# Will this change to a Trainium2 kernel pass its check?

The kernel runs 4 model parts in a row (deberta, vae, musicgen, opt350) on the 8 cores of one Trainium2 chip. It is written with Tile and Bass and kept as a source tree under src/, which a build step joins into one file. The check builds it, runs it in the instruction-level simulator with the race detector on, and compares the outputs with a reference. The source before the change passes.

## The change

~~~diff
--- a/src/deberta/ffn.py
+++ b/src/deberta/ffn.py
@@ -75,7 +75,7 @@
             ready.append(residual(k, s, m, bank, "b_down", d.x1, d))
         s.pe.last(*d.w_down, *d.hid)
         squared = square(k, s, d.work, d.sq, PARTS, centre(k, s, d.z, d.zb, d.work, 6, ready, PARTS))
-        dve.after(*deviation(k, s, d.sq, d.stat[:], 7, PARTS, squared, lambda: keep_warm(k, 5, 11)))
+        dve.after(*deviation(k, s, d.sq, d.stat[:], 7, PARTS, squared, lambda: keep_warm(k, 5, 20)))
         c, y = own(d.work[:]), own(d.y0T[:])
         spread = own(d.stat[:].unsqueeze(1)).to_broadcast([128, 2, *c.shape[2:]])
         rooted = [dve.up(nc.vector.tensor_tensor(c[:, b:b + 2], c[:, b:b + 2], spread, ALU.mult)) for b in (0, 2)]
--- a/src/musicgen/attention.py
+++ b/src/musicgen/attention.py
@@ -73,7 +73,7 @@
         s.act.last(m.hT, m.small, k.mp.cols, k.consts.eps, k.arena.psum, m.kT, m.s, m.p, m.soft)
 def to_memory(k, m):
     with k.sections.open("m_cross") as s:
-        keep_warm(k, 7, 12)
+        keep_warm(k, 7, 4)
         ready = normed(k, s, m, "c", project_out(k, s, m.got[0], m.w["o"], 12))
         kept = list(project(k, s, m, ready, ((4, "cq", m.qT, False),)))
         attend(k, s, m, m.ckT, m.cv, m.mix[1], False, kept)
--- a/src/schedule.py
+++ b/src/schedule.py
@@ -21,7 +21,7 @@
 from src.opt350 import layer as opt350
 from src.opt350.config import VECTORS as OPT_VECTORS
 from src.opt350.plan import Plan as OptPlan
-from src.vae import conv, edges
+from src.vae import conv, edges, fuse
 from src.vae import layer as vae
 from src.vae import output as vae_output
 from src.vae.config import VECTORS as VAE_VECTORS
@@ -52,19 +52,25 @@
         for p in (k.vp, k.mp, k.op):
             p.turn(7)
         turn_back.finish(k, d)
+        fuse.first(k, e)
+        turn_back.turn(k, d)
         k.stream.hold(e.norms[0].got[:])
         musicgen.load(k, m, "o")
     def second():
         k.stream.hold(e.norms[1].got[:])
-        opt350.load(k, o, "k_past", "v_past")
+        opt350.load(k, o, "k_past")
     def third():
         k.stream.hold(e.got_x[:])
-        musicgen.load(k, m, "co", "up", "down")
+        musicgen.load(k, m, "co")
+        opt350.load(k, o, "v_past")
+        musicgen.load(k, m, "up")
     return first, second, third
 def beside_musicgen(k, d, m, o, only):
     def first():
+        memory.keys_and_values(k, m)
         opt_attention.turn_keys(k, o, 0)
         k.stream.hold(m.got[0][:])
+        musicgen.load(k, m, "down")
         opt350.load(k, o, "up")
     def second():
         opt_attention.turn_keys(k, o, 1)
@@ -98,8 +104,6 @@
         vae.run(k, e, d.y0T, beside_vae(k, d, e, m, o))
         opt_attention.clear(k, o)
         only = dict(cond=nc.sync.partition_id() == 0)
-        turn_back.turn(k, d)
-        memory.keys_and_values(k, m)
         opt_attention.turn_keys(k, o, 2)
         k.stream.hold(e.rows[:])
         opt350.load(k, o, "q", "k", "v", "o")
--- a/src/vae/layer.py
+++ b/src/vae/layer.py
@@ -16,7 +16,6 @@
         x.gather_each(4, lambda r: got[0][:, r, :], v.norms[0].pay[:])
         tables.load(k, tables.SILU)
         beside[0]()
-        fuse.first(k, v)
         conv.prepare(k, v)
         conv.first(k, v, y0T)
         x.gather(0, got[1][:], v.norms[1].pay[:])
~~~

## Review

The diff moves fuse.first, turn_back.turn and memory.keys_and_values into the beside callbacks and reorders several loads in src/schedule.py. This look asks what order the calls in src/schedule.py have before the change, and what run and beside_vae enclose.

~~~text
$ cat -n src/schedule.py | sed -n '28,107p'
28	from src.vae.plan import Plan as VaePlan
29	class Kernel:
30	    def __init__(self, tc, ins, outs, stack):
31	        self.tc, self.nc, self.ins, self.outs = tc, tc.nc, ins, outs
32	        self.arena = Arena(tc, stack)
33	        self.consts = Consts(self.nc, self.arena, 0)
34	        self.sections = Sections(tc, self.nc, self.arena.psum)
35	        self.stream = Stream(tc, self.nc.sync, "stream", 12)
36	        self.start = Stream(tc, self.nc.scalar, "start", 5)
37	        self.side = Stream(tc, self.nc.gpsimd, "side", 4)
38	    def read_index(self):
39	        self.rank_g = self.nc.gpsimd.partition_id()
40	        self.parity_g = self.rank_g % 2
41	def params(k, stream, layer, prefix, names, slot):
42	    vectors = [(n, k.ins[prefix + n] if n != "time" else k.ins[prefix + n][0, :]) for n in names]
43	    return Params(k, layer, vectors, PARAMS + 512 * slot, stream)
44	def small_loads(k):
45	    k.consts.load_rest(k.stream)
46	    k.vp = params(k, k.stream, "v", "vae_", VAE_VECTORS, 1)
47	    k.mp = params(k, k.stream, "m", "musicgen_", MUSICGEN_VECTORS, 2)
48	    k.op = params(k, k.stream, "o", "opt350_", OPT_VECTORS, 3)
49	def beside_vae(k, d, e, m, o):
50	    def first():
51	        k.consts.cast()
52	        for p in (k.vp, k.mp, k.op):
53	            p.turn(7)
54	        turn_back.finish(k, d)
55	        k.stream.hold(e.norms[0].got[:])
56	        musicgen.load(k, m, "o")
57	    def second():
58	        k.stream.hold(e.norms[1].got[:])
59	        opt350.load(k, o, "k_past", "v_past")
60	    def third():
61	        k.stream.hold(e.got_x[:])
62	        musicgen.load(k, m, "co", "up", "down")
63	    return first, second, third
64	def beside_musicgen(k, d, m, o, only):
65	    def first():
66	        opt_attention.turn_keys(k, o, 0)
67	        k.stream.hold(m.got[0][:])
68	        opt350.load(k, o, "up")
69	    def second():
70	        opt_attention.turn_keys(k, o, 1)
71	        k.stream.hold(m.got[1][:])
72	        deberta.store_output(k, d, only)
73	    def third():
74	        k.stream.hold(m.got_tail[:])
75	        opt350.load(k, o, "down")
76	    return first, second, third
77	def last_stores(k, m, e, only):
78	    vae_output.store_output(k, e, only)
79	    musicgen_output.store(k, m)
80	def run(tc, ins, outs):
81	    with ExitStack() as stack:
82	        stack.enter_context(tc.manual_schedule())
83	        k = Kernel(tc, ins, outs, stack)
84	        nc = k.nc
85	        d, e, m, o = DebertaPlan(k.arena), VaePlan(k.arena), MusicgenPlan(k.arena), OptPlan(k.arena)
86	        k.read_index()
87	        k.consts.load_eye(k.start)
88	        deberta_load.first(k, d)
89	        keep_warm(k, 4, 7, k.consts.ones)
90	        tables.load(k, tables.LN_EXP)
91	        k.dp = params(k, k.side, "d", "deberta_", DEBERTA_VECTORS, 0)
92	        deberta.project_and_mix(k, d, lambda: small_loads(k))
93	        vae.load(k, e, "c1", "c2", *"kvqo")
94	        k.dp.turn(7)
95	        edges.load(k, e)
96	        heads = lambda: musicgen.load(k, m, "mem", "ck", "cv", "q", "k", "v", "cq")
97	        deberta.feed_forward(k, d, heads, conv.tokens, e.norms[0].pay)
98	        vae.run(k, e, d.y0T, beside_vae(k, d, e, m, o))
99	        opt_attention.clear(k, o)
100	        only = dict(cond=nc.sync.partition_id() == 0)
101	        turn_back.turn(k, d)
102	        memory.keys_and_values(k, m)
103	        opt_attention.turn_keys(k, o, 2)
104	        k.stream.hold(e.rows[:])
105	        opt350.load(k, o, "q", "k", "v", "o")
106	        homes = [deberta.home(d), vae_output.home(e)]
107	        musicgen.run(k, m, e.rows, o.xT, homes, beside_musicgen(k, d, m, o, only))
~~~

src/schedule.py shows memory.keys_and_values at line 102, ahead of musicgen.run at 107; the change puts it in the first callback of beside_musicgen. This look asks which engines and tiles memory.keys_and_values uses, in the module that schedule.py line 102 names.

~~~text
$ cat -n src/musicgen/memory.py | sed -n '1,50p'
1	from src.common.gemm import accumulate
2	from src.musicgen.config import MB, T
3	def keys_and_values(k, m):
4	    nc = k.nc
5	    with k.sections.open("m_memory") as s:
6	        ps = k.arena.bank_bf(1)[:, 0:MB * T].rearrange("p (a t) -> p a t", t=T)
7	        for a in range(MB):
8	            mm = nc.tensor.transpose(ps[:, a, :], m.mem[:, 128 * a:128 * a + 128], k.consts.eye[:])
9	        s.dve.after(s.pe, s.pe.up(mm))
10	        s.pe.after(s.dve, s.dve.up(nc.vector.tensor_copy(m.memT[:], ps)))
11	        out = k.arena.bank(2)
12	        accumulate(nc, out[:, 0:T], [(m.w["ck"][:, a, :], m.memT[:, a, :]) for a in range(MB)])
13	        s.dve.after(s.pe, s.pe.up(accumulate(nc, out[:, 128:256], [(m.memT[:, a, :], m.w["cv"][:, a, :]) for a in range(MB)])))
14	        s.dve.up(nc.vector.tensor_copy(m.ckT[:], out[:, 0:T]))
15	        s.dve.up(nc.vector.tensor_copy(m.cv[:], out[:, 128:256]))
16	        s.pe.last(m.mem, m.memT, m.w["ck"], m.w["cv"], k.consts.eye, k.arena.psum)
17	        s.dve.last(m.memT, m.ckT, m.cv, k.arena.psum)
~~~

The moved call memory.keys_and_values now sits in the first callback that schedule.py line 107 hands to musicgen.run. This look asks where src/musicgen/layer.py calls the callbacks in relation to to_memory, which the diff also touches.

~~~text
$ cat -n src/musicgen/layer.py | sed -n '1,60p'
1	from src.common.exchange import Exchange
2	from src.musicgen import attention, mlp, output
3	def load(k, m, *names):
4	    for n in names:
5	        if n == "mem":
6	            k.stream.load(m.mem, (m.mem[:], k.ins["musicgen_mem"][:, :]))
7	        else:
8	            k.stream.rows(m.w[n], k.ins["musicgen_w_" + n][:, :])
9	def run(k, m, source, xT, homes, beside):
10	    with Exchange(k, [m.got[0][:], m.got[1][:], m.got_tail[:], m.got_rows[:], *(h[0] for h in homes)], 4 + len(homes)) as x:
11	        attention.to_itself(k, m, source)
12	        x.gather(0, m.got[0][:], m.mix[0][:], hold=True)
13	        x.collect(4, homes[:1])
14	        beside[0]()
15	        attention.to_memory(k, m)
16	        x.gather(1, m.got[1][:], m.mix[1][:], hold=True)
17	        x.collect(5, homes[1:])
18	        beside[1]()
19	        mlp.expand(k, m)
20	        x.gather(2, m.got_tail[:], m.tail[:].rearrange("p a t -> p (a t)"), hold=True)
21	        beside[2]()
22	        mlp.contract(k, m)
23	        x.scatter(3, m.got_rows[:], m.part[:], "R (S p) c -> S (R p) c", p=16)
24	    output.take_tail(k, m, xT)
~~~

layer.py lines 14 and 15 put the callback, hence the moved keys_and_values, after gather 0 and before to_memory; memory.py uses PSUM banks 1 and 2 and writes ckT and cv on DVE. This look asks which banks and waits attention.py, the file of the second hunk, uses around to_memory.

~~~text
$ cat -n src/musicgen/attention.py | sed -n '1,80p'
1	from concourse import mybir
2	from src.common import rows
3	from src.common.softmax import soften
4	from src.common.warm import keep_warm
5	from src.musicgen.config import KB, SCALE, T
6	ALU, ACT = mybir.AluOpType, mybir.ActivationFunctionType
7	def project(k, s, m, ready, jobs):
8	    nc = k.nc
9	    for a in range(KB):
10	        s.pe.after(*ready[a])
11	        for bank, w, out, rowwise in jobs:
12	            lhsT, rhs = (m.hT[:, a, :], m.w[w][:, a, :]) if rowwise else (m.w[w][:, a, :], m.hT[:, a, :])
13	            mm = nc.tensor.matmul(k.arena.bank(bank)[:, 0:T], lhsT, rhs, start=a == 0, stop=a == KB - 1)
14	            if a == KB - 1:
15	                s.pe.up(mm)
16	    for i, (bank, w, out, rowwise) in enumerate(jobs):
17	        e = s.dve if i % 2 == 0 else s.act
18	        e.after(s.pe, s.pe.n - len(jobs) + 1 + i)
19	        copy = nc.vector.tensor_copy if i % 2 == 0 else nc.scalar.copy
20	        yield e, e.up(copy(out[:], k.arena.bank(bank)[:, 0:T]))
21	def attend(k, s, m, kT, v, mix, masked, kept):
22	    nc, bank = k.nc, k.arena.bank
23	    pe, dve = s.pe, s.dve
24	    heads = [slice(64 * h, 64 * h + 64) for h in range(2)]
25	    for step in kept[:2]:
26	        pe.after(*step)
27	    scores = [bank(2 + h)[:, 0:T] for h in range(2)]
28	    at = [pe.up(nc.tensor.matmul(scores[h], m.qT[rows_, :], kT[rows_, :], start=True, stop=True)) for h, rows_ in enumerate(heads)]
29	    keep_warm(k, 7, 9)
30	    finished = soften(k, s, scores, m.p, m.soft, SCALE, at, (k.consts.causal32, m.s) if masked else None)
31	    ps = k.arena.bank_bf(6)[:, 0:2 * T].rearrange("p (h t) -> p h t", h=2)
32	    for step in kept[2:]:
33	        pe.after(*step)
34	    for h in range(2):
35	        pe.after(dve, finished[h])
36	        mm = nc.tensor.transpose(ps[:, h, :], m.p[:, h, :], k.consts.eye[:])
37	    dve.after(pe, pe.up(mm))
38	    pe.after(dve, dve.up(nc.vector.tensor_copy(m.pT[:], ps)))
39	    for h, rows_ in enumerate(heads):
40	        mm = nc.tensor.matmul(bank(7)[rows_, 0:T], v[:, rows_], m.pT[:, h, :], start=True, stop=True)
41	    dve.after(pe, pe.up(mm))
42	    dve.up(nc.vector.tensor_copy(mix[:], bank(7)[:, 0:T]))
43	def project_out(k, s, got, w, warm):
44	    steps = []
45	    for n in range(2):
46	        for r in range(8):
47	            mm = k.nc.tensor.matmul(k.arena.bank(n), got[:, r, :], w[:, r, 512 * n:512 * n + 512], start=False, stop=r == 7, skip_group_check=True)
48	        steps.append((s.pe, s.pe.up(mm)))
49	    keep_warm(k, 7, warm)
50	    return steps
51	def normed(k, s, m, which, ready, then=None, between=None):
52	    banks = [k.arena.bank(n) for n in range(2)]
53	    parts = [(x, m.xn[:, 512 * n:512 * n + 512]) for n, x in enumerate(banks)]
54	    return turned(k, s, m, which, rows.normalize(k, s, list(zip(banks, ready)), parts, m.small, then, between))
55	def turned(k, s, m, which, parts, same=False):
56	    return rows.turn(k, s, m.xn, m.hT, k.mp.span("g_" + which, KB), k.mp.span("b_" + which, KB), parts, (2, 3), same)
57	def finish(k, s, m, pe, dve, act):
58	    s.pe.last(m.xn, m.hT, k.consts.eye, k.arena.psum, *pe)
59	    s.dve.last(m.xn, m.hT, m.small, k.mp.cols, k.arena.psum, *dve)
60	    s.act.last(m.xn, m.hT, m.small, k.mp.cols, k.consts.eps, k.arena.psum, *act)
61	def to_itself(k, m, source):
62	    nc = k.nc
63	    with k.sections.open("m_self") as s:
64	        for n in range(2):
65	            nc.tensor.matmul(k.arena.bank(n), k.consts.eye[:], source[:], start=True, stop=True)
66	        keep_warm(k, 7, 6)
67	        parts = rows.normalize(k, s, [(source[:], None)], [(source[:], m.xn[:, 0:512])], m.small)
68	        ready = turned(k, s, m, "a", parts, same=True)
69	        kept = list(project(k, s, m, ready, ((4, "q", m.qT, False), (5, "k", m.kT, False), (6, "v", m.v, True))))
70	        attend(k, s, m, m.kT, m.v, m.mix[0], True, kept)
71	        s.pe.last(source, m.xn, m.hT, k.consts.eye, k.arena.psum, m.w["q"], m.w["k"], m.w["v"], m.qT, m.kT, m.v, m.p, m.pT)
72	        s.dve.last(source, m.xn, m.hT, m.small, k.mp.cols, k.arena.psum, m.qT, m.v, m.s, m.p, m.pT, m.soft, m.mix[0], k.consts.all32)
73	        s.act.last(m.hT, m.small, k.mp.cols, k.consts.eps, k.arena.psum, m.kT, m.s, m.p, m.soft)
74	def to_memory(k, m):
75	    with k.sections.open("m_cross") as s:
76	        keep_warm(k, 7, 12)
77	        ready = normed(k, s, m, "c", project_out(k, s, m.got[0], m.w["o"], 12))
78	        kept = list(project(k, s, m, ready, ((4, "cq", m.qT, False),)))
79	        attend(k, s, m, m.ckT, m.cv, m.mix[1], False, kept)
80	        finish(k, s, m, (m.w["o"], m.w["cq"], m.got[0], m.qT, m.ckT, m.cv, m.p, m.pT),
~~~

attention.py lines 64-65 seed banks 0 and 1 with source, and line 47 accumulates on banks n with start=False in m_cross; memory.py line 6 names bank_bf(1), now called between them. Does bank_bf(1) alias bank(1)?

~~~text
$ grep -rnE 'def (bank|bank_bf|at|place|take|hold|load|rows|open|gather|gather_each|collect|turn_keys|clear)\b|psum|\.bank_bf\(' src
src/opt350/tail.py:37:        s.pe.last(*(o.w[n] for n in "qkvo"), o.xT, o.q_diag, o.kT, o.qk, o.ones, o.p16, o.new, o.v_past, o.pT, o.mix, k.consts.eye, k.consts.all32, k.arena.psum)
src/opt350/tail.py:38:        s.act.last(o.p, o.small, o.pT, k.arena.psum)
src/opt350/tail.py:39:        s.dve.last(o.q, o.k, o.v, o.q_two, o.qk, o.q_diag, o.small, o.p, o.p16, o.new, o.vnew, o.mix, o.xT, o.part[0], k.op.cols, k.consts.all32, k.arena.psum)
src/opt350/tail.py:54:        s.pe.last(o.w["up"], o.w["down"], o.x1b, o.hid, o.got[0], o.zb, o.sq, k.consts.eye, k.consts.ones, k.arena.psum)
src/opt350/tail.py:55:        s.act.last(o.work, o.sq, o.stat, o.hid, k.op.cols, k.consts.eps, k.arena.psum)
src/opt350/tail.py:56:        s.dve.last(o.z, o.zb, o.work, o.stat, o.x1, o.x1b, o.part[1], k.op.cols, k.arena.psum)
src/opt350/tail.py:64:            ps = k.arena.bank_bf(4 + half)[0:B, 0:512]
src/opt350/tail.py:70:        s.pe.last(o.x1b, o.got[1], o.zb, o.sq, k.consts.eye, k.consts.ones, k.arena.psum)
src/opt350/tail.py:71:        s.act.last(o.work, o.sq, o.stat, o.y, k.consts.eps, k.arena.psum)
src/opt350/tail.py:72:        s.dve.last(o.z, o.zb, o.work, o.stat, o.x1b, o.y, k.op.cols, k.arena.psum)
src/opt350/layer.py:3:def load(k, o, *names):
src/opt350/attention.py:7:def clear(k, o):
src/opt350/attention.py:10:def turn_keys(k, o, j):
src/opt350/attention.py:13:        ps = k.arena.bank_bf(3).rearrange("p (i l t) -> p i l t", i=4, l=2)
src/opt350/attention.py:21:        s.pe.last(o.k_past, k.consts.eye, k.arena.psum)
src/opt350/attention.py:22:        s.act.last(o.kT, k.arena.psum)
src/opt350/attention.py:62:    ps = k.arena.bank_bf(5)[:, 0:4 * B].rearrange("p (l c) -> p l c", l=2)
src/deberta/turn_back.py:21:            ps = k.arena.bank_bf(p)[0:HALF, 0:KB * 128]
src/deberta/turn_back.py:26:        s.pe.last(d.y0T, d.y0T_rest, k.arena.psum, k.consts.eye)
src/deberta/turn_back.py:27:        s.act.last(d.y0, k.arena.psum)
src/deberta/attention.py:52:        return self.arena.bank_bf(bank)[:, 0:128 * n].rearrange("p (a t) -> p a t", t=128)
src/deberta/attention.py:77:        ps = self.arena.bank_bf(6)[p0:128, 512:640]
src/deberta/attention.py:89:        ps = self.arena.bank_bf(0)[:, 0:KB * 2 * HALF].rearrange("p (a h t) -> p a h t", h=2, t=HALF)
src/deberta/attention.py:129:        ps = backwards(self.arena.bank_bf(6)[rows, 512:640])
src/deberta/attention.py:162:    a, psum = Attention(k, d), k.arena.psum
src/deberta/attention.py:169:        s.dve.last(d.mixA, d.mix, d.b, *d.s, *d.pT, *d.win, d.small, psum)
src/deberta/attention.py:170:        s.act.last(*d.s, *d.p, *d.pT, d.small, d.b, d.qT[1], psum)
src/deberta/attention.py:172:        s.pe.last(*d.qT, *d.kT, *d.p, *d.pT, d.v, d.mix, d.xT, d.w_qkv[0], k.consts.eye, psum)
src/deberta/attention.py:178:        s.dve.last(d.mixB, d.mix, d.b, *d.pT, d.small, psum)
src/deberta/attention.py:179:        s.act.last(d.s[0], d.p[0], *d.pT, d.small, d.xoT, psum)
src/deberta/attention.py:180:        s.pe.last(*d.p, *d.pT, d.v, d.mix, d.x_own, k.consts.eye, psum)
src/deberta/ffn.py:93:        s.pe.last(d.zb, d.sq, k.arena.psum, k.consts.ones, k.consts.eye)
src/deberta/ffn.py:95:        act.last(d.work, d.sq, d.stat, d.y0T, pay, k.dp.cols, k.consts.eps, k.arena.psum)
src/deberta/ffn.py:96:        dve.last(d.z, d.zb, d.work, d.sq, d.stat, d.x1, d.y0T, pay, k.arena.psum, k.dp.cols)
src/deberta/load.py:26:    def rows(start, span, n):
src/deberta/qkv.py:15:        ps = self.k.arena.bank_bf(i % 4)[:, 0:DIM].rearrange("p (a t) -> p a t", t=128)
src/deberta/qkv.py:38:        ps = self.k.arena.bank_bf(bank)
src/musicgen/output.py:13:        s.pe.last(m.got_tail, k.consts.eye, k.arena.psum)
src/musicgen/output.py:14:        s.dve.last(xT, k.arena.psum)
src/musicgen/output.py:23:        s.pe.last(k.consts.all, m.got_rows, k.arena.psum)
(104 lines in all)
~~~

The diff names loads of down, up, co, k_past and v_past by string; which lines of src/ hold the names and addresses of those weights, and of mem and got_x?

~~~text
$ grep -rnE '"(down|co|up|k_past|v_past|ck)"|self\.(mem|memT|ckT|cv|got_x|w)\b|arena\.(at|take|place|sbuf)|def (__init__)\(self, arena' src
src/opt350/config.py:6:SPEC = {f"opt350_w_{n}": (None, CORES) for n in ("q", "k", "v", "up")}
src/opt350/config.py:7:SPEC |= {f"opt350_b_{n}": (CORES,) for n in ("q", "k", "v", "up")}
src/opt350/config.py:8:SPEC |= {f"opt350_w_{n}": (CORES, None) for n in ("o", "down")}
src/opt350/tail.py:49:            act.after(pe, pe.up(accumulate(nc, ps, [(o.w["up"][:, a, block(b)], o.x1b[:, a, :]) for a in range(KB)])))
src/opt350/tail.py:53:        parts(k, s, o, 1, lambda a: [(o.w["down"][:, b, block(a)], o.hid[:, b, :]) for b in range(HB)], o.x1)
src/opt350/tail.py:54:        s.pe.last(o.w["up"], o.w["down"], o.x1b, o.hid, o.got[0], o.zb, o.sq, k.consts.eye, k.consts.ones, k.arena.psum)
src/opt350/layer.py:5:        if n in ("k_past", "v_past"):
src/opt350/plan.py:5:    def __init__(self, arena):
src/opt350/plan.py:6:        at, o = arena.place, OPT_WEIGHTS
src/opt350/plan.py:7:        self.w = {n: at(f"o_w_{n}", [128, KB, 128], BF, o + 2_048 * i) for i, n in enumerate("qkv")}
src/opt350/plan.py:8:        self.w["o"] = at("o_w_o", [128, DIM], BF, o + 6_144)
src/opt350/plan.py:9:        self.w["up"] = at("o_w_up", [128, KB, HID], BF, o + 8_192)
src/opt350/plan.py:10:        self.w["down"] = at("o_w_down", [128, HB, DIM], BF, OPT_DOWN)
src/deberta/plan.py:5:    def __init__(self, arena):
src/deberta/plan.py:6:        at = arena.place
src/musicgen/config.py:9:SPEC = {f"musicgen_w_{n}": (None, CORES) for n in ("q", "k", "v", "cq", "ck", "cv", "up")} | {"musicgen_w_down": (CORES, None)}
src/musicgen/mlp.py:15:        steps = project_out(k, s, m.got[1], m.w["co"], 4)
src/musicgen/mlp.py:37:                w = m.w["up"][:, a, 128 * b:128 * b + 128]
src/musicgen/mlp.py:45:            mm = accumulate(nc, tail[:, a, :], [(m.w["down"][:, b, 128 * a:128 * a + 128], m.hid[:, b, T - TAIL:T]) for b in range(HB)])
src/musicgen/mlp.py:49:        s.pe.last(m.x, m.xn, m.hT, m.hid, m.got[1], m.w["co"], m.w["up"], m.w["down"], k.consts.eye, k.consts.eye32, k.arena.psum)
src/musicgen/mlp.py:58:            s.dve.after(s.pe, s.pe.up(accumulate(nc, ps, [(m.hid[:, b, :], m.w["down"][:, b, cols]) for b in range(HB)])))
src/musicgen/mlp.py:60:        s.pe.last(m.hid, m.w["down"], k.arena.psum)
src/musicgen/plan.py:5:    def __init__(self, arena):
src/musicgen/plan.py:6:        at, o = arena.place, MUSICGEN_WEIGHTS
src/musicgen/plan.py:7:        self.w = {n: at(f"m_w_{n}", [128, KB, 128], BF, o + 2_048 * i) for i, n in enumerate(("q", "k", "v", "cq"))}
src/musicgen/plan.py:9:        self.w |= {n: at(f"m_w_{n}", [128, MB, 128], BF, o + 1_536 * i) for i, n in enumerate(("ck", "cv"))}
src/musicgen/plan.py:11:        self.w |= {n: at(f"m_w_{n}", [128, KB, DIM], BF, o + 16_384 * i) for i, n in enumerate(("o", "co"))}
src/musicgen/plan.py:13:        self.w["up"] = at("m_w_up", [128, KB, HID], BF, o)
src/musicgen/plan.py:14:        self.mem = at("m_mem", [128, MEM], BF, o + 8_192)
src/musicgen/plan.py:15:        self.memT = at("m_memT", [128, MB, T], BF, o + 9_728)
src/musicgen/plan.py:16:        self.ckT = at("m_ckT", [128, T], BF, o + 11_264)
src/musicgen/plan.py:17:        self.cv = at("m_cv", [128, 128], BF, o + 11_520)
src/musicgen/plan.py:18:        self.w["down"] = at("m_w_down", [128, HB, DIM], BF, MUSICGEN_DOWN)
src/musicgen/memory.py:12:        accumulate(nc, out[:, 0:T], [(m.w["ck"][:, a, :], m.memT[:, a, :]) for a in range(MB)])
src/musicgen/memory.py:16:        s.pe.last(m.mem, m.memT, m.w["ck"], m.w["cv"], k.consts.eye, k.arena.psum)
src/vae/plan.py:13:    def __init__(self, arena):
src/vae/plan.py:14:        at, o = arena.place, VAE_WEIGHTS
src/vae/plan.py:17:        self.w = {n: at(f"v_w_{n}", [128, KB, DIM], BF, o + 4_096 * i) for i, n in enumerate("qkvo")}
src/vae/plan.py:26:        self.got_x = at("v_got_x", [128, 8, KB, MINE], BF, o)
src/schedule.py:59:        opt350.load(k, o, "k_past", "v_past")
(52 lines in all)
~~~

The bank grep did not show whether bank_bf(1) aliases bank(1), and its list was cut at 40 lines; plan.py files place weights through arena.place, with musicgen's down at MUSICGEN_DOWN and opt350's at OPT_DOWN. Which file defines bank, place, MUSICGEN_DOWN, the sections and the stream?

~~~text
$ grep -rnE 'class (Arena|Sections|Stream|Section|Exchange)|def (bank|bank_bf|place|hold|release|open|up|last|after)\(|^[A-Z_]+(DOWN|WEIGHTS|PAST)[A-Z_, ]* ?=|^import.*addresses' src
src/vae/steps.py:6:def place(k, banks, m):
src/common/section.py:6:    def up(self, inst, by=1):
src/common/section.py:10:    def after(self, other, n=None):
src/common/section.py:13:    def last(self, *tensors):
src/common/section.py:17:class Sections:
src/common/section.py:22:    def open(self, name, dma=()):
src/common/section.py:29:class Section:
src/common/arena.py:10:class Arena:
src/common/arena.py:19:    def place(self, name, shape, dtype, offset):
src/common/arena.py:27:    def bank(self, i, n=1):
src/common/arena.py:33:    def bank_bf(self, i, n=1):
src/common/stream.py:1:class Stream:
src/common/stream.py:11:    def hold(self, tensor):
src/common/exchange.py:6:class Exchange:
src/common/map.py:3:VAE_WEIGHTS = 7_936
src/common/map.py:7:OPT_WEIGHTS = DEBERTA_UP
src/common/map.py:8:MUSICGEN_DOWN = OPT_WEIGHTS + 16_384
src/common/map.py:9:DEBERTA_DOWN = DEBERTA_UP + 36_864
src/common/map.py:12:OPT_DOWN = DEBERTA_TOKENS
src/common/map.py:16:MUSICGEN_WEIGHTS = DEBERTA_HEADS
src/build.py:181:    def place(name):
~~~

The grep answered: bank, bank_bf and place are in src/common/arena.py at lines 19-33. This look asks whether bank(1) and bank_bf(1) view the same PSUM bytes.

~~~text
$ cat -n src/common/arena.py | sed -n '1,50p'
1	from bisect import bisect
2	from concourse import mybir
3	BF, F32 = mybir.dt.bfloat16, mybir.dt.float32
4	SIZE = 212_800
5	BANK = 512
6	PARTS = (0, 3, 6)
7	class Psum:
8	    def __init__(self):
9	        self.touched = []
10	class Arena:
11	    def __init__(self, tc, stack):
12	        self.nc = tc.nc
13	        self.base = -(-self.nc.sbuf_base // 64) * 64
14	        slack = self.base - self.nc.sbuf_base
15	        stack.enter_context(self.nc.sbuf_tensor("arena", [128, SIZE + slack], mybir.dt.uint8))
16	        ends = (*PARTS[1:], 8)
17	        self.parts = [stack.enter_context(self.nc.psum_tensor(f"psum{a}", [128, (b - a) * BANK], F32)) for a, b in zip(PARTS, ends)]
18	        self.psum = Psum()
19	    def place(self, name, shape, dtype, offset):
20	        width = mybir.dt.size(dtype) if hasattr(mybir.dt, "size") else {BF: 2, F32: 4}[dtype]
21	        for n in shape[1:]:
22	            width *= n
23	        assert offset % 32 == 0 and 0 <= offset and offset + width <= SIZE, (name, offset, width)
24	        return self.nc.alloc_sbuf_tensor_at(name, shape, dtype, offset=self.base + offset)
25	    def part(self, i):
26	        return self.parts[bisect(PARTS, i) - 1]
27	    def bank(self, i, n=1):
28	        assert self.part(i) is self.part(i + n - 1), (i, n)
29	        at = i - PARTS[bisect(PARTS, i) - 1]
30	        if self.part(i) not in self.psum.touched:
31	            self.psum.touched.append(self.part(i))
32	        return self.part(i)[:, at * BANK:(at + n) * BANK]
33	    def bank_bf(self, i, n=1):
34	        return self.bank(i, n).bitcast(BF)
~~~

The diff moves loads past k.stream.hold, and the grep placed that class in src/common/stream.py at line 1. This look asks what hold and the loads wait on.

~~~text
$ cat -n src/common/stream.py | sed -n '1,50p'
1	class Stream:
2	    def __init__(self, tc, engine, name, depth):
3	        self.tc, self.engine, self.name, self.turn = tc, engine, name, 0
4	        self.ring = [tc.alloc_semaphore(f"{name}_{i}") for i in range(depth)]
5	    def load(self, tensor, *pieces):
6	        sem = self.ring[self.turn % len(self.ring)]
7	        self.turn += 1
8	        with self.tc.tile_critical(name=f"{self.name}_{self.turn}", done={(sem, 16 * len(pieces)): [tensor[:]]}):
9	            for out, in_ in pieces:
10	                self.engine.dma_start(out=out, in_=in_).then_inc(sem, 16)
11	    def hold(self, tensor):
12	        self.engine.keepalive_nop([self.engine.lower_ap(tensor)])
13	    def rows(self, tensor, source, first=0):
14	        blocks = source.shape[0] // 128
15	        self.load(tensor, (tensor[:, first:first + blocks, :], source.rearrange("(a p) c -> p a c", p=128)))
~~~

The memory of the reordered loads rests on constants that the grep placed in src/common/map.py, lines 3 to 16. This look asks what areas MUSICGEN_DOWN and MUSICGEN_WEIGHTS share.

~~~text
$ cat -n src/common/map.py | sed -n '1,40p'
1	PARAMS = 5_376
2	EDGES = 7_424
3	VAE_WEIGHTS = 7_936
4	MUSICGEN_WORK = VAE_WEIGHTS
5	OPT_WORK = 33_408
6	DEBERTA_UP = VAE_WEIGHTS + 40_960
7	OPT_WEIGHTS = DEBERTA_UP
8	MUSICGEN_DOWN = OPT_WEIGHTS + 16_384
9	DEBERTA_DOWN = DEBERTA_UP + 36_864
10	VAE_WORK = DEBERTA_DOWN
11	DEBERTA_TOKENS = DEBERTA_DOWN + 36_864
12	OPT_DOWN = DEBERTA_TOKENS
13	OPT_TURNED = DEBERTA_TOKENS + 8_192
14	HOME_1 = DEBERTA_TOKENS + 18_432
15	DEBERTA_HEADS = DEBERTA_TOKENS + 30_720
16	MUSICGEN_WEIGHTS = DEBERTA_HEADS
~~~

The diff calls turn_back.turn inside the first callback of beside_vae after fuse.first; the bank grep showed src/deberta/turn_back.py line 21 using bank_bf(p) on PE. This look asks which banks turn writes and who waits for them, so that banks of fuse and conv can be compared.

~~~text
$ cat -n src/deberta/turn_back.py | sed -n '1,40p'
1	from concourse import mybir
2	from src.deberta.config import HALF, KB
3	from src.deberta.steps import scale_block
4	ALU = mybir.AluOpType
5	def finish(k, d):
6	    nc, first = k.nc, lambda t: t.rearrange("p b (h t) -> p b h t", h=2)[:, :, :, 0:16]
7	    with k.sections.open("d_finish") as s:
8	        c, stat = first(d.work[:, 0:4, :]), first(d.stat[:].unsqueeze(1))
9	        s.dve.up(nc.vector.tensor_tensor(c, c, stat.to_broadcast([128, 4, 2, 16]), ALU.mult))
10	        rest = d.work[:, 4:KB, :]
11	        s.dve.up(nc.vector.tensor_tensor(rest, rest, d.stat[:].unsqueeze(1).to_broadcast(list(rest.shape)), ALU.mult))
12	        s.dve.after(s.dve)
13	        for b in range(KB):
14	            out, value = (first(d.y0T[:])[:, b], c[:, b]) if b < 4 else (d.y0T_rest[:, b - 4, :], d.work[:, b, :])
15	            scale_block(k, s.dve, s.act, out, value, k.dp.col("g_m", b), k.dp.col("b_m", b))
16	        s.dve.last(d.work, d.stat, d.y0T, d.y0T_rest, k.dp.cols)
17	def turn(k, d):
18	    nc, source = k.nc, lambda m: d.y0T[:, m, :] if m < 4 else d.y0T_rest[:, m - 4, :]
19	    with k.sections.open("d_turn_back") as s:
20	        for p in range(2):
21	            ps = k.arena.bank_bf(p)[0:HALF, 0:KB * 128]
22	            for m in range(KB):
23	                mm = nc.tensor.transpose(ps[:, 128 * m:128 * m + 128], source(m)[:, HALF * p:HALF * p + HALF], k.consts.eye[:])
24	            s.act.after(s.pe, s.pe.up(mm))
25	            s.act.up(nc.scalar.copy(d.y0[:, p, :], ps))
26	        s.pe.last(d.y0T, d.y0T_rest, k.arena.psum, k.consts.eye)
27	        s.act.last(d.y0, k.arena.psum)
~~~

The diff brings turn_back.turn forward from after vae.run to directly after fuse.first, and turn may overwrite banks that fuse or conv keep open. Which banks does src/vae/fuse.py name, and on which lines, and where is fuse.first defined?

~~~text
$ grep -rnE 'def |bank\(|banks|bank_bf|start=|sections.open' src/vae/fuse.py
6:def turn(k, s, w, wT, jobs):
9:        ps = k.arena.bank_bf(bank).rearrange("p (m c) -> p m c", m=2)
17:def product(k, s, left, right, out, blocks, e):
20:            mm = k.nc.tensor.matmul(k.arena.bank(bank), left[:, m, block(a)], right[:, m, :], start=m == 0, stop=m == KB - 1)
23:        e.up(copy(out[:, a, :], k.arena.bank(bank)))
24:def image(k, s, w, b, bank):
25:    ps = k.arena.bank(bank)[:, 0:KB]
28:            mm = k.nc.tensor.matmul(ps[:, n:n + 1], w[:, m, block(n)], b[:, m:m + 1], start=m == 0, stop=m == KB - 1)
31:def first(k, v):
32:    with k.sections.open("v_fuse0") as s:
36:        for name, banks in (("k", (4, 5)), ("q", (6, 7)), ("v", (2, 3))):
37:            turn(k, s, v.w[name], v.wT[name], tuple(zip(banks, (s.act, s.dve))))
41:def in_gap(k, v, s, n):
46:def second(k, v):
47:    with k.sections.open("v_fuse1") as s:
54:def permuted(t):
57:def third(k, v):
59:    with k.sections.open("v_fuse2") as s:
69:            out = k.arena.bank(2 + m // 2)[:, block(m % 2)]
70:            mm = nc.tensor.matmul(out, v.x1c[:, m, :], k.consts.eye32[:], start=m % 2 == 0, stop=False, skip_group_check=True)
~~~

memory.py line 6 and attention.py lines 65 and 47 meet in PSUM bank 1, since arena.py line 34 makes bank_bf a bitcast of bank. Turn uses banks 0 and 1 too, but before m_self. Left open: the SBUF neighbours of the moved loads, the full vae bank list, section.py ordering, and the keep_warm counts. Does the run fail on values alone?

## Verdict

1. The change moves memory.keys_and_values from schedule.py line 102, ahead of musicgen.run, into the callback at musicgen/layer.py line 14, between to_itself and to_memory.
2. attention.py lines 64-65 seed banks 0 and 1 with source. The seed is the residual: line 47 adds the product with w["o"] to it with start=False in m_cross, and normed reads the sum.
3. memory.py line 6 takes bank_bf(1), which arena.py lines 33-34 make a bitcast of bank 1. The transposes of line 8 write MB * T bf16 elements there. plan.py puts memT at o + 9,728 and ckT at o + 11,264, so that is 1,536 bytes, or 384 of the 512 fp32 columns.
4. Before, the seed followed these transposes. Now they follow the seed and erase those columns of it. This is the heaviest risk and it fires: in bank 1 m_cross no longer adds to the seed. Bank 2 is scratch for scores (line 27), and turn_keys uses bank 3.
5. Both writers of bank 1 are PE matmuls, in program order, so a race there is unlikely. The values written to bank 1 are likely all finite, so NaN is unlikely.
6. turn_back.turn writes banks 0 and 1 before m_self seeds them, so it spares that residual. fuse.first uses banks 2 to 7 (fuse.py line 36). Whether conv holds banks 0 or 1 there was not read.
7. Open: SBUF placement and queue waits of the moved loads of down, v_past and up, section.py, and the keep_warm counts. A deadlock or race there is possible but weighs less.

Forecast: wrong values.

## The check

~~~text
tile_stack_deberta_vae_musicgen_opt350.py: 49 modules, 2196 lines
Relative error of output 0 in the simulator: 2.824e-03
Relative error of output 1 in the simulator: 3.828e-03
Relative error of output 2 in the simulator: 5.068e-01
Relative error of output 3 in the simulator: 7.187e-01
E   AssertionError: relative error 5.068494e-01 > 2e-2 in output 2
E   assert 0.5068494297136983 < 0.02
1 failed
~~~

## Finding the cause

The check names outputs 2 and 3 at 0.507 and 0.719, which agrees with the erased seed in bank 1. A replacement bank must be ordered against neighbours in other sections. This look asks how src/common/section.py orders PSUM between one section and the next.

~~~text
$ cat -n src/common/section.py | sed -n '1,60p'
1	from src.common.arena import Psum
2	ENGINES = ("tensor", "scalar", "vector", "gpsimd", "sync")
3	class Steps:
4	    def __init__(self, engine, sem, done):
5	        self.engine, self.sem, self.done, self.n = engine, sem, done, 0
6	    def up(self, inst, by=1):
7	        inst.then_inc(self.sem, by)
8	        self.n += by
9	        return self.n
10	    def after(self, other, n=None):
11	        if n != 0:
12	            self.engine.wait_ge(other.sem, other.n if n is None else n)
13	    def last(self, *tensors):
14	        assert self.n, "nothing counted yet"
15	        whole = lambda t: t if isinstance(t, Psum) or hasattr(t, "space") and hasattr(t, "ap") and not hasattr(t, "alloc_name") else t[:]
16	        self.done.setdefault((self.sem, self.n), []).extend(map(whole, tensors))
17	class Sections:
18	    def __init__(self, tc, nc, psum, sets=2):
19	        self.tc, self.nc, self.psum, self.turn = tc, nc, psum, 0
20	        self.sets = [{e: tc.alloc_semaphore(f"step_{e}_{i}") for e in ENGINES[:4]} for i in range(sets)]
21	        self.dma = {}
22	    def open(self, name, dma=()):
23	        sems = self.sets[self.turn % len(self.sets)]
24	        self.turn += 1
25	        for d in dma:
26	            if d not in self.dma:
27	                self.dma[d] = self.tc.alloc_semaphore(f"dma_{d}")
28	        return Section(self, name, sems, {d: self.dma[d] for d in dma})
29	class Section:
30	    def __init__(self, owner, name, sems, dma):
31	        self.done, self.psum = {}, owner.psum
32	        self.guard = owner.tc.tile_critical(name=name, done=self.done)
33	        nc = owner.nc
34	        self.pe, self.act, self.dve, self.pool = (Steps(getattr(nc, e), sems[e], self.done) for e in ENGINES[:4])
35	        self.dma = {d: Steps(nc.sync, sem, self.done) for d, sem in dma.items()}
36	    def __enter__(self):
37	        self.guard.__enter__()
38	        self.psum.touched.clear()
39	        return self
40	    def __exit__(self, *error):
41	        parts = [t[:] for t in self.psum.touched]
42	        for listed in self.done.values():
43	            listed[:] = [x for t in listed for x in (parts if isinstance(t, Psum) else [t])]
44	        return self.guard.__exit__(*error)
~~~

memory.py runs directly before turn_keys(k, o, 0) in the changed callback, and the bank grep showed bank_bf(3) at opt350/attention.py line 13. This look asks which banks and waits turn_keys has, so that a new bank for the transposes can be chosen.

~~~text
$ cat -n src/opt350/attention.py | sed -n '5,24p'
5	from src.opt350.config import B, KB, PAST, SCALE
6	ALU, ACT = mybir.AluOpType, mybir.ActivationFunctionType
7	def clear(k, o):
8	    k.nc.gpsimd.memset(o.q_diag[:], 0.0)
9	    k.nc.gpsimd.memset(o.ones[:], 1.0)
10	def turn_keys(k, o, j):
11	    nc = k.nc
12	    with k.sections.open(f"o_keys{j}") as s:
13	        ps = k.arena.bank_bf(3).rearrange("p (i l t) -> p i l t", i=4, l=2)
14	        for i in range(4):
15	            for l in range(2):
16	                for h in range(2):
17	                    block = o.k_past[:, 4 * j + i, h, 64 * l:64 * l + 64]
18	                    mm = nc.tensor.transpose(ps[64 * h:64 * h + 64, i, l, :], block, k.consts.eye[:])
19	        s.act.after(s.pe, s.pe.up(mm))
20	        s.act.up(nc.scalar.copy(o.kT[:, 4 * j:4 * j + 4], ps))
21	        s.pe.last(o.k_past, k.consts.eye, k.arena.psum)
22	        s.act.last(o.kT, k.arena.psum)
23	def project(k, s, o):
24	    nc, dve = k.nc, s.dve
~~~

attention.py line 56 hands banks (2, 3) to rows.turn, and line 54 hands banks 0 and 1 to rows.normalize. This look asks whether anything else in src/common/rows.py uses a bank that must survive the callback between m_self and m_cross.

~~~text
$ cat -n src/common/rows.py | sed -n '1,70p'
1	from concourse import mybir
2	ALU, ACT = mybir.AluOpType, mybir.ActivationFunctionType
3	SPLIT = 5
4	def normalize(k, s, sources, parts, small, then=None, between=None):
5	    nc, dve, act = k.nc, s.dve, s.act
6	    for i, (ap, step) in enumerate(sources):
7	        if step:
8	            dve.after(*step)
9	        dve.up(nc.vector.bn_stats(small[:, 6 * i:6 * i + 6], ap))
10	        if between and i == 0:
11	            between()
12	    mean, var, r, shift = (small[:, i:i + 1] for i in (12, 13, 14, 15))
13	    dve.after(dve)
14	    dve.up(nc.vector.bn_aggr(small[:, 12:14], small[:, 0:6 * len(sources)]))
15	    act.after(dve)
16	    act.up(nc.scalar.activation(r, var, ACT.Ln, bias=k.consts.eps[0:var.shape[0], :]))
17	    act.after(act)
18	    dve.after(act, act.up(nc.scalar.activation(r, r, ACT.Exp, scale=-0.5)))
19	    free = then() if then else None
20	    centred = lambda x, xn: dve.up(nc.vector.tensor_scalar(xn, x, mean, r, ALU.subtract, ALU.mult))
21	    if len(parts) == 1:
22	        return [(dve, centred(*parts[0]))] * 2
23	    if then:
24	        first = centred(*parts[0])
25	        dve.after(*free)
26	        return [(dve, first), (dve, centred(*parts[1]))]
27	    act.after(dve, dve.up(nc.vector.scalar_tensor_tensor(shift, mean, -1.0, r, ALU.mult, ALU.mult)))
28	    x, xn = parts[1]
29	    return [(dve, centred(*parts[0])), (act, act.up(nc.scalar.activation(xn, x, ACT.Identity, bias=shift, scale=r)))]
30	def turn(k, s, xn, hT, gain, bias, ready, banks, same=False):
31	    nc, t, steps = k.nc, xn.shape[0], {}
32	    ranges = (range(SPLIT), range(SPLIT, 8))
33	    views = [k.arena.bank_bf(b)[:, 0:len(r) * t].rearrange("p (a t) -> p a t", t=t) for b, r in zip(banks, ranges)]
34	    for part, blocks in enumerate(ranges):
35	        for a in blocks:
36	            if a in (0, 4):
37	                s.pe.after(*ready[a // 4])
38	            c = 128 * (a % 4 if same else a)
39	            mm = nc.tensor.transpose(views[part][:, a - blocks[0], :], xn[:, c:c + 128], k.consts.eye[0:t, 0:t])
40	        s.pe.up(mm)
41	    for part, (e, blocks) in enumerate(zip((s.dve, s.act), ranges)):
42	        e.after(s.pe, s.pe.n - 1 + part)
43	        for a in blocks:
44	            ps, g, b = views[part][:, a - blocks[0], :], gain[:, a:a + 1], bias[:, a:a + 1]
45	            if part:
46	                e.up(nc.scalar.activation(hT[:, a, :], ps, ACT.Identity, bias=b, scale=g))
47	            else:
48	                e.up(nc.vector.tensor_scalar(hT[:, a, :], ps, g, b, ALU.mult, ALU.add))
49	            steps[a] = e, e.n
50	    return [steps[a] for a in range(8)]
~~~

Section.py lines 38-43 hand each section's touched PSUM parts to its last counts; rows.py names no bank but those passed in. Line 13 of opt350/attention.py shows bank 3 as scratch of turn_keys. Do the mem transposes in bank 3, with bank 2 kept for the products, leave outputs 2 and 3 right?

The check names output 2, with a relative error of 0.507 against 0.02, and prints 0.719 for output 3. musicgen/attention.py lines 64-65 seed banks 0 and 1 with source, and m_cross adds to them at line 47 with start=False, so both banks hold the residual from m_self to m_cross. memory.py lines 6-8 transpose mem into bank_bf(1), the same bytes as bank 1. The change moved keys_and_values from ahead of musicgen.run into the callback at musicgen/layer.py line 14, between seed and sum. The seed in bank 1 is lost to the transposes of mem. No wait is missing; the bank is live. Output 3 is likely wrong because opt350 takes its input xT from musicgen.

~~~diff
--- a/src/musicgen/memory.py
+++ b/src/musicgen/memory.py
@@ -3,7 +3,7 @@
 def keys_and_values(k, m):
     nc = k.nc
     with k.sections.open("m_memory") as s:
-        ps = k.arena.bank_bf(1)[:, 0:MB * T].rearrange("p (a t) -> p a t", t=T)
+        ps = k.arena.bank_bf(3)[:, 0:MB * T].rearrange("p (a t) -> p a t", t=T)
         for a in range(MB):
             mm = nc.tensor.transpose(ps[:, a, :], m.mem[:, 128 * a:128 * a + 128], k.consts.eye[:])
         s.dve.after(s.pe, s.pe.up(mm))
~~~

The check likely passes, with outputs 2 and 3 back well below 2e-2. Bank 3 is scratch in m_self and in turn_keys, and both sections list their PSUM parts in last, so the neighbours should be ordered. Outputs 0 and 1 should stay as printed.

~~~text
tile_stack_deberta_vae_musicgen_opt350.py: 49 modules, 2196 lines
Relative error of output 0 in the simulator: 2.824e-03
Relative error of output 1 in the simulator: 3.828e-03
Relative error of output 2 in the simulator: 4.706e-03
Relative error of output 3 in the simulator: 8.278e-03
1 passed
~~~

## Why

In src/musicgen/attention.py, to_itself seeds PSUM banks 0 and 1 with source at lines 64-65, and project_out, called from to_memory, adds to them with start=False at line 47. The change called memory.keys_and_values between the two, at musicgen/layer.py line 14, where its transposes into bank_bf(1), a bitcast of bank 1, replaced part of the seed. The changed kernel gave relative errors of 0.507 in output 2 and 0.719 in output 3. With those transposes in bank 3 and nothing else altered, the check passed at 4.706e-03 and 8.278e-03, which isolates the bank. To carry away: keys_and_values passed with its transposes in bank 1 when it ran before the seed, failed with them there between seed and sum, and passed in that place with them in bank 3.

Read before the verdict: src/schedule.py:28-107, src/musicgen/memory.py:1-50, src/musicgen/layer.py:1-60, src/musicgen/attention.py:1-80, src/common/arena.py:1-50, src/common/stream.py:1-50, src/common/map.py:1-40, src/deberta/turn_back.py:1-40.
